# Will this change to a Trainium2 kernel pass its check?

The kernel runs 3 model parts in a row (w2v, aftf, olmo1) on the 8 cores of one Trainium2 chip. It is written with Tile and Bass and kept as a source tree under src/, which a build step joins into one file. The check builds it, runs it in the instruction-level simulator with the race detector on, and compares the outputs with a reference. The source before the change passes.

## The change

~~~diff
--- a/src/common/stores.py
+++ b/src/common/stores.py
@@ -4,8 +4,8 @@
     def parts(rank):
         return [(rows(dst, first, step, 32 * rank, 32), src[32 * h : 32 * h + 32, :]) for h, (first, step) in enumerate(stripes)]
     exchange.to_root(K, dst, parts, K.nc.sync)
-def send_rows(K, dst, src, c=0):
-    exchange.to_root(K, dst, lambda rank: [(dst[32 * rank : 32 * rank + 32, c : c + src.shape[1]], src)], K.nc.scalar)
+def send_rows(K, dst, *pieces):
+    exchange.to_root(K, dst, lambda rank: [(dst[32 * rank : 32 * rank + 32, c : c + src.shape[1]], src) for c, src in pieces], K.nc.scalar)
 def store(K, *moves):
     with K.tc.If(K.rank == 0):
         for dst, src in moves:
--- a/src/olmo1/down.py
+++ b/src/olmo1/down.py
@@ -1,7 +1,7 @@
 from src.common.section import section
-GROUPS = ((0, 3), (3, 4))
+GROUPS = ((0, 2), (2, 3), (3, 4))
 def part(K, ch):
-    nc, a, h = K.nc, K.A, int(ch == 3)
+    nc, a, h = K.nc, K.A, max(ch - 1, 0)
     out = a[f"p3_s{h}"]
     with section(K, f"down_olmo1_{ch}") as s:
         for half, (clock, copy) in enumerate(((s.dve, nc.vector.tensor_copy), (s.act, nc.scalar.copy))):
@@ -43,8 +43,9 @@
             rows = a.half(6 + n0 // 8)[0:32, 0 : 128 * min(8, tiles - n0)]
             for n in range(n0, min(n0 + 8, tiles)):
                 step = nc.tensor.transpose(rows[:, 128 * (n - n0) : 128 * (n - n0) + 128], yT[:, 32 * n : 32 * n + 32], ident[:, :])
-            s.dve.wait(s.pe.tick(step))
-            s.dve.tick(nc.vector.tensor_copy(y[:, 128 * n0 : 128 * n0 + rows.shape[1]], rows))
+            s.act.wait(s.pe.tick(step))
+            s.act.tick(nc.scalar.copy(y[:, 128 * n0 : 128 * n0 + rows.shape[1]], rows))
         s.last(s.pe, parts, res, ident, yT)
-        s.last(s.dve, y, a.pair[2], a.pair[3])
+        s.last(s.dve, yT, a.pair[2])
+        s.last(s.act, y, a.pair[3])
 
--- a/src/olmo1/plan.py
+++ b/src/olmo1/plan.py
@@ -12,14 +12,10 @@
     "sg0": (193 * KB, (128, 256), F32, 16, 16),
     "sg1": (194 * KB, (128, 256), F32, 16, 16),
     "y1T": (66 * KB, (128, 256), BF16, 15, 17),
-    "p3_s0": (102 * KB, (128, 8, 384), BF16, 17, 17),
-    "p3_s1": (114 * KB, (128, 8, 128), BF16, 17, 17),
-    "p3_d0": (127 * KB, (128, 8, 384), BF16, 16, 17),
-    "p3_d1": (133 * KB, (128, 8, 128), BF16, 16, 17),
-    "y3T0": (67 * KB, (128, 384), BF16, 17, 17),
-    "y3T1": (66 * KB + 512, (128, 128), BF16, 17, 17),
-    "y3_0": (121 * KB, (32, 1536), BF16, 17, 17),
-    "y3_1": (124 * KB, (32, 512), BF16, 17, 17),
+    **{f"p3_s{h}": ((102 + o) * KB, (128, 8, n), BF16, 17, 17) for h, (o, n) in enumerate(((0, 256), (4, 128), (6, 128)))},
+    **{f"p3_d{h}": ((127 + o) * KB, (128, 8, n), BF16, 16, 17) for h, (o, n) in enumerate(((0, 256), (4, 128), (6, 128)))},
+    **{f"y3T{h}": (66 * KB + o, (128, n), BF16, 17, 17) for h, (o, n) in enumerate(((512, 256), (1024, 128), (1280, 128)))},
+    **{f"y3_{h}": ((121 + o) * KB, (32, n), BF16, 17, 17) for h, (o, n) in enumerate(((0, 1024), (2, 512), (3, 512)))},
     "vec3": (197 * KB + 320, (128, 16), F32, 0, 15),
     "vec3_b": (197 * KB + 384, (128, 16), BF16, 0, 5),
 }
--- a/src/schedule.py
+++ b/src/schedule.py
@@ -36,26 +36,26 @@
         gather(K, "h0_1", "h0_s")
         both = attend.Attend(K, (w2v.A, w2v.B))
         rest = qkv.Rest(K, load.project(K) + load.kept(K) + load.up(K) + load.down(K) + load.after(K) + aftf_load.positions(K) + aftf_load.after(K) + olmo1_load.vectors(K))
-        attend.steps(K, both, 11, rest, head=lambda s: w2v_enter.tiles(K, s))
+        attend.steps(K, both, 12, rest, head=lambda s: w2v_enter.tiles(K, s))
         scatter(K, "mixA_d", "mixA_s")
-        attend.steps(K, both, 4, rest, loads={0: olmo1_load.gate_up(K, "up_l0", "up_h0", "up_l1")})
+        attend.steps(K, both, 3, rest, kept=attend.FLIPS, loads={0: olmo1_load.gate_up(K, "up_l0", "up_h0", "up_l1")})
         project.matmuls(K, A)
         project.statistics(K, A)
         aftf_load.columns(K)
         project.norm(K, A)
         project.columns(K, A)
         gather(K, "hA_d", "hA_s")
-        attend.steps(K, both, 6, rest)
-        project.bias(K, A)
+        attend.steps(K, both, 5, rest)
         tables.load(K, ACTF.Gelu_apprx_tanh)
         olmo1_load.cast(K)
         mlp.run(K, A, range(4), range(4), dve=False, loads=olmo1_load.gate_up(K, "up_h1") + aftf_load.early(K) + olmo1_load.gate_up(K, "gate_l0"))
         olmo1_fold.run(K, "up", 0)
         olmo1_fold.run(K, "up", 1)
         scatter(K, "pA_d0", "pA_s0")
+        project.bias(K, A)
         mlp.run(K, A, downs=range(4, 8), dve=False)
         pA = scatter(K, "pA_d1", "pA_s1", later=True)
-        attend.steps(K, both, 5, rest, loads={3: aftf_load.late(K, 0)})
+        attend.steps(K, both, 6, rest, loads={4: aftf_load.late(K, 0)})
         pA()
     with exchange.round_of(K, 6, "mixB_d", "x1_d", "hB_d", "mix2_d", "h2_d0", "h2_d1"):
         scatter(K, "mixB_d", "mixB_s")
@@ -107,12 +107,12 @@
         z3()
         scatter(K, "pB_d0", "pB_s0")
         scatter(K, "pB_d1", "pB_s1")
-        stores.send_rows(K, a["y1_root0"], a["y2"][0:32, :])
+        stores.send_rows(K, a["y1_root0"], (0, a["y2"][0:32, :]))
         gateup.quarter(K, 0, olmo1_load.down(K, "dn00", "dn01", "dn10", "dn11"))
         gateup.quarter(K, 1)
         finish.run(K, B)
-    names = ("p2_1_d0", "p2_1_d1", "p3_d0", "p3_d1", "y0_root", "y1_root1", "y2_root")
-    with exchange.round_of(K, 8, *names):
+    names = ("p2_1_d0", "p2_1_d1", "p3_d0", "p3_d1", "p3_d2", "y0_root", "y1_root1", "y2_root")
+    with exchange.round_of(K, 9, *names):
         stores.send_stripes(K, a["y0_root"], w2v.B.stripes, a["yB"])
         gateup.quarter(K, 2)
         gateup.quarter(K, 3)
@@ -124,15 +124,15 @@
         stores.store(K, *stores.stripe_moves(K, a["y0_root"], w2v.B.stripes))
         for c in range(4):
             down.part(K, c)
-            if c > 1:
-                scatter(K, f"p3_d{c - 2}", f"p3_s{c - 2}")
+            if c:
+                scatter(K, f"p3_d{c - 1}", f"p3_s{c - 1}")
         finish.run(K, D)
-        warm.run(K, 8)
-        stores.send_rows(K, a["y1_root1"], a["y2"][32:64, :])
+        stores.send_rows(K, a["y1_root1"], (0, a["y2"][32:64, :]))
         down.total(K, 0)
-        stores.send_rows(K, a["y2_root"], a["y3_0"][:, :], 0)
         down.total(K, 1)
-        stores.send_rows(K, a["y2_root"], a["y3_1"][:, :], 1536)
+        stores.send_rows(K, a["y2_root"], (0, a["y3_0"][:, :]), (1024, a["y3_1"][:, :]))
+        down.total(K, 2)
+        stores.send_rows(K, a["y2_root"], (1536, a["y3_2"][:, :]))
         stores.store(K, (K.outs[1][256:512, :], a["y1_root1"][:, :]))
     stores.store(K, (K.outs[2][:, :], a["y2_root"][:, :]))
 def gather(K, dst, src, later=False):
--- a/src/w2v/attend.py
+++ b/src/w2v/attend.py
@@ -12,7 +12,7 @@
         yield q - g.spans[b][0], q // 256, q % 256 // 32, (stop - q) // 32
         q = stop
 FLIPS = (4, 6)
-BREAK = 3
+BREAK = 2
 class Attend:
     def __init__(self, K, groups):
         self.K, self.s, self.i = K, None, 0
@@ -30,9 +30,9 @@
         return self.todo[i] if 0 <= i < len(self.todo) else None
     def step(self, rest=None):
         K, s, i, n = self.K, self.s, self.i, len(self.todo)
-        if self.at(i - 3):
-            self.copied.append(copy(K, s, self.todo[i - 3], i - 3, *self.flipped[i - 3]))
-        elif 0 <= i - 3 < n:
+        if self.at(i - 4):
+            self.copied.append(copy(K, s, self.todo[i - 4], i - 4, *self.flipped[i - 4]))
+        elif 0 <= i - 4 < n:
             self.copied.append(self.copied[-1])
         if rest:
             rest.go(s, i, 0)
@@ -42,18 +42,19 @@
             self.exps.append(self.exps[-1])
         if rest:
             rest.go(s, i, 1)
-        if self.at(i - 2):
-            self.flipped.append(flip(K, s, i - 2, FLIPS[(i - 2) % 2], self.scaled[i - 2], self.copied[-2:-1]))
-        elif 0 <= i - 2 < n:
-            self.flipped.append((self.flipped[-1][0], FLIPS[(i - 2) % 2]))
+        if self.at(i - 3):
+            self.flipped.append(flip(K, s, i - 3, FLIPS[(i - 3) % 2], self.scaled[i - 3], self.copied[-2:-1]))
+        elif 0 <= i - 3 < n:
+            self.flipped.append((self.flipped[-1][0], FLIPS[(i - 3) % 2]))
         if rest:
             rest.go(s, i, 2)
         if self.at(i - 1):
             self.scaled.append(scale(K, s, i - 1, self.exps[i - 1]))
         elif 0 <= i - 1 < n:
             self.scaled.append(self.scaled[-1])
-        if self.ends(i - 3):
-            self.mixed.append(mix(K, s, *self.todo[i - 3][:2], self.copied[-2:], self.mixed[-1:]))
+        for j, block in ((i - 5, 0), (i - 4, 1)):
+            if self.ends(j) and self.todo[j][1] == block:
+                self.mixed.append(mix(K, s, *self.todo[j][:2], self.copied[-2:], self.mixed[-1:]))
         self.i += 1
 def weigh(K, s, unit, i, pair_free, p_free):
     nc, a = K.nc, K.A
--- a/src/w2v/plan.py
+++ b/src/w2v/plan.py
@@ -52,7 +52,7 @@
     "bd1": (68 * KB, (96, 1024), BF16, 0, 13),
     "st1": (62 * KB + 512, (128, 6, 16), F32, 0, 1),
     "stg1": (197 * KB + 768, (128, 2, 16), F32, 4, 13),
-    "att1": (63 * KB, (128, 24, 4), F32, 2, 6),
+    "att1": (63 * KB, (128, 22, 4), F32, 2, 6),
     "zg": (64 * KB, (96, 1024), BF16, 4, 7),
 }
 
--- a/src/w2v/qkv.py
+++ b/src/w2v/qkv.py
@@ -39,8 +39,8 @@
     return cols.rearrange("p (i two) -> p i two", two=2)[:, :, odd]
 class Rest:
     CHUNKS = {2: (2, 1), 3: (2, 1), 4: (2, 1), 5: (2, 1), 8: (1, 1), 9: (1, 0), 12: (0, 1), 13: (0, 1), 14: (0, 1)}
-    WARM = {0: 3, 1: 7, 6: 2, 7: 2, 20: 4, 21: 3, 22: 3, 23: 3, 24: 2}
-    NEEDS = (5, 10, 11, 16)
+    WARM = {0: 3, 1: 7, 6: 2, 7: 2, 19: 4, 20: 3, 21: 3, 22: 3, 23: 2}
+    NEEDS = (5, 10, 11, 15)
     def __init__(self, K, loads):
         self.K, self.h0, self.h1, self.marks, self.loads = K, K.A["h0_0"], K.A["h0_1"], [], loads
         self.free = {5: [], 7: []}
~~~

## Review

The change reorders the attention pipeline in src/w2v/attend.py, splits the down projection of src/olmo1/down.py in three groups, moves tiles in src/olmo1/plan.py and shrinks att1 in src/w2v/plan.py. Which lines of src/w2v/attend.py decide the waits between weigh, scale, flip, copy and mix, and how are lists such as copied and flipped indexed?

~~~text
$ cat -n src/w2v/attend.py | sed -n '1,80p'
1	from src.common.section import section
2	from src.common.types import ACTF, ALU, AX
3	from src.w2v.config import BLOCK
4	from src.w2v.load import BV
5	def units(g, b):
6	    q0, n = g.spans[b]
7	    return [(g, b, e, q0 + 128 * i, 128 * i) for i in range(n // 128) for e in range(2)] + [(g, b, None, q0 + n - 64, n - 64)]
8	def pieces(g, b):
9	    q, end = g.spans[b][0], sum(g.spans[b])
10	    while q < end:
11	        stop = min(end, (q // 256 + 1) * 256)
12	        yield q - g.spans[b][0], q // 256, q % 256 // 32, (stop - q) // 32
13	        q = stop
14	FLIPS = (4, 6)
15	BREAK = 3
16	class Attend:
17	    def __init__(self, K, groups):
18	        self.K, self.s, self.i = K, None, 0
19	        first, second = ([u for b in range(2) for u in units(g, b)] for g in groups)
20	        self.todo = first + [None] * BREAK + second
21	        self.exps, self.scaled, self.flipped, self.copied, self.mixed = [], [], [], [], []
22	    def into(self, s):
23	        self.s = s
24	    def ends(self, i):
25	        if not 0 <= i < len(self.todo) or not self.todo[i]:
26	            return False
27	        after = self.todo[i + 1] if i + 1 < len(self.todo) else None
28	        return not after or after[:2] != self.todo[i][:2]
29	    def at(self, i):
30	        return self.todo[i] if 0 <= i < len(self.todo) else None
31	    def step(self, rest=None):
32	        K, s, i, n = self.K, self.s, self.i, len(self.todo)
33	        if self.at(i - 3):
34	            self.copied.append(copy(K, s, self.todo[i - 3], i - 3, *self.flipped[i - 3]))
35	        elif 0 <= i - 3 < n:
36	            self.copied.append(self.copied[-1])
37	        if rest:
38	            rest.go(s, i, 0)
39	        if self.at(i):
40	            self.exps.append(weigh(K, s, self.todo[i], i, self.exps[-2:-1], [m for m, _ in self.flipped[i - 4 : i - 3]]))
41	        elif i < n:
42	            self.exps.append(self.exps[-1])
43	        if rest:
44	            rest.go(s, i, 1)
45	        if self.at(i - 2):
46	            self.flipped.append(flip(K, s, i - 2, FLIPS[(i - 2) % 2], self.scaled[i - 2], self.copied[-2:-1]))
47	        elif 0 <= i - 2 < n:
48	            self.flipped.append((self.flipped[-1][0], FLIPS[(i - 2) % 2]))
49	        if rest:
50	            rest.go(s, i, 2)
51	        if self.at(i - 1):
52	            self.scaled.append(scale(K, s, i - 1, self.exps[i - 1]))
53	        elif 0 <= i - 1 < n:
54	            self.scaled.append(self.scaled[-1])
55	        if self.ends(i - 3):
56	            self.mixed.append(mix(K, s, *self.todo[i - 3][:2], self.copied[-2:], self.mixed[-1:]))
57	        self.i += 1
58	def weigh(K, s, unit, i, pair_free, p_free):
59	    nc, a = K.nc, K.A
60	    g, b, e, q0, _ = unit
61	    q, pair, p, att = a["q" + g.name], a.pair[i % 2], a[f"p{i % 4}"], a["att1"]
62	    st = att[:, i, :]
63	    s.pe.wait(*pair_free)
64	    for half in range(2):
65	        c = BLOCK * b + 320 * half
66	        for e1 in (0, 1) if e is None else (e,):
67	            rows, kT = slice(64 * e1, 64 * e1 + 64), a[f"kT{e1}"]
68	            out, cols = (pair[rows, half, 0:320], slice(q0, q0 + 64)) if e is None else (pair[:, half, 0:320], slice(q0, q0 + 128))
69	            step = nc.tensor.matmul(out, lhsT=q[:, cols], rhs=kT[:, c : c + 320], start=True, stop=True)
70	    s.dve.wait(s.pe.tick(step))
71	    top = s.dve.tick(nc.vector.tensor_reduce(out=st[:, 0:1], in_=pair[:, :, 0:320], axis=AX.XY, op=ALU.max, negate=True))
72	    s.act.wait(top, *p_free)
73	    out = p[:, :].rearrange("p (h c) -> p h c", h=2)
74	    s.last(s.pe, q, a["kT0"], a["kT1"])
75	    s.last(s.act, pair, att, p)
76	    return s.act.tick(nc.scalar.activation(out=out, in_=pair[:, :, 0:320], func=ACTF.Exp, bias=st[:, 0:1], scale=1.0, accum_out=st[:, 1:2]))
77	def scale(K, s, i, ready):
78	    nc, p, att = K.nc, K.A[f"p{i % 4}"], K.A["att1"]
79	    st = att[:, i, :]
80	    s.dve.wait(ready)
~~~

In the old src/w2v/attend.py, weigh writes p{i % 4} after flipped[i - 4], pair[i % 2] after exps[-2:-1], and att1 is indexed by i. Changed flip(i - 3) waits copied[-2:-1], which is copied[i - 5]. Which bytes and engines do flip, copy and mix use, and what does steps do between sections?

~~~text
$ cat -n src/w2v/attend.py | sed -n '77,156p'
77	def scale(K, s, i, ready):
78	    nc, p, att = K.nc, K.A[f"p{i % 4}"], K.A["att1"]
79	    st = att[:, i, :]
80	    s.dve.wait(ready)
81	    s.dve.wait(s.dve.tick(nc.vector.reciprocal(st[:, 2:3], st[:, 1:2])))
82	    s.last(s.dve, p, att)
83	    return s.dve.tick(nc.vector.tensor_scalar(out=p[:, :], in0=p[:, :], scalar1=st[:, 2:3], scalar2=None, op0=ALU.mult))
84	def flip(K, s, i, bank, ready, bank_free):
85	    nc, p, ps = K.nc, K.A[f"p{i % 4}"], K.A.half(bank)
86	    s.pe.wait(ready, *bank_free)
87	    for r in range(5):
88	        step = nc.tensor.transpose(ps[:, 128 * r : 128 * r + 128], p[:, 128 * r : 128 * r + 128], K.A["ident"][:, :])
89	    s.last(s.pe, p, K.A["ident"], K.A.pair[bank // 2])
90	    return s.pe.tick(step), bank
91	def copy(K, s, unit, i, ready, bank):
92	    nc, a = K.nc, K.A
93	    _, b, e, _, c = unit
94	    cols = a.half(bank)[:, 0:640].rearrange("p (r t) -> p r t", r=5)
95	    clock, put = (s.dve, nc.vector.tensor_copy) if i % 4 == 3 else (s.act, nc.scalar.copy)
96	    clock.wait(ready)
97	    for e1 in (0, 1) if e is None else (e,):
98	        pT, n = a[f"pT{2 * b + e1}"], 64 if e is None else 128
99	        step = put(pT[:, :, c : c + n], cols[:, :, 64 * e1 : 64 * e1 + 64] if e is None else cols)
100	        s.last(clock, pT, a.pair[bank // 2])
101	    return clock.tick(step)
102	def mix(K, s, g, b, ready, bank_free):
103	    nc, a, n = K.nc, K.A, g.spans[b][1]
104	    out, mixed = a.bank(5)[:, 0:n], a[f"mix{g.name}_s"]
105	    s.pe.wait(*ready, *bank_free)
106	    for r in range(5):
107	        for e in range(2):
108	            rows, pT = slice(64 * e, 64 * e + 64), a[f"pT{2 * b + e}"]
109	            step = nc.tensor.matmul(out[rows, :], lhsT=a["v"][:, 5 * b + r, rows], rhs=pT[:, r, 0:n], start=r == 0, stop=r == 4)
110	            s.last(s.pe, pT, a["v"])
111	    s.dve.wait(s.pe.tick(step))
112	    for c, h, s0, ns in pieces(g, b):
113	        dst, src = mixed[:, s0 : s0 + ns, 32 * h : 32 * h + 32], out[:, c : c + 32 * ns].rearrange("p (s i) -> p s i", i=32)
114	        step = nc.vector.tensor_scalar(out=dst, in0=src, scalar1=a["vec1"][:, BV : BV + 1], scalar2=None, op0=ALU.add)
115	    s.last(s.dve, mixed, a["vec1"], a.pair[2])
116	    return s.dve.tick(step)
117	def steps(K, attend, n, rest=None, kept=FLIPS[:1], head=None, loads={}):
118	    with section(K, f"attend{attend.i}") as s:
119	        if head:
120	            head(s)
121	        attend.into(s)
122	        for i in range(n):
123	            attend.step(rest)
124	            if i in loads:
125	                K.stream.put(K, s, loads[i], (s.pe, s.pe.n))
126	    assert len(attend.copied) == len(attend.flipped) or attend.flipped[-1][1] in kept, "the transposes of a paused unit would be lost"
~~~

Flip i - 3 lands in bank 4 or 6, copy runs on the act or, at i % 4 == 3, the dve engine, and mix uses bank 5 with copied[-2:]. The lists above show copied, flipped and the assertion on kept in steps. Which phases of src/schedule.py stand between the attention parts, before and after the paused transposes?

~~~text
$ cat -n src/schedule.py | sed -n '1,80p'
1	from src.aftf import enter, mix, near
2	from src.aftf import groups as aftf_groups
3	from src.aftf import load as aftf_load
4	from src.aftf import plan as aftf_plan
5	from src.common import arena, consts, exchange, finish, mlp, project, stores, tables, warm
6	from src.common.context import Kernel
7	from src.common.types import ACTF
8	from src.olmo1 import down, gateup
9	from src.olmo1 import enter as olmo1_enter
10	from src.olmo1 import fold as olmo1_fold
11	from src.olmo1 import load as olmo1_load
12	from src.olmo1 import plan as olmo1_plan
13	from src.w2v import attend, load, qkv
14	from src.w2v import enter as w2v_enter
15	from src.w2v import config as w2v
16	from src.w2v import plan as w2v_plan
17	from src.w2v.groups import GROUP
18	PLAN = {**consts.PLAN, **w2v_plan.PLAN, **aftf_plan.PLAN, **olmo1_plan.PLAN}
19	def run(tc, ins, outs):
20	    nc = tc.nc
21	    with nc.sbuf_tensor("arena", [128, arena.SIZE // 4], arena.F32) as slab:
22	        K = Kernel(tc, ins, outs, arena.Arena(nc, slab, PLAN))
23	        with tc.manual_schedule():
24	            stages(K)
25	def stages(K):
26	    a, load_ = K.A, K.stream.issue
27	    A, B, (C, D), P = GROUP["A"], GROUP["B"], aftf_groups.STRIPES, aftf_groups.PROJECT
28	    load_(K, "first", load.first(K))
29	    load.entered(K)
30	    consts.make(K)
31	    qkv.zeros(K)
32	    load_(K, "late_rows", load.late_rows(K) + aftf_load.rows(K))
33	    K.read_rank()
34	    with exchange.round_of(K, 5, "h0_1", "mixA_d", "hA_d", "pA_d0", "pA_d1"):
35	        w2v_enter.rows_first(K)
36	        gather(K, "h0_1", "h0_s")
37	        both = attend.Attend(K, (w2v.A, w2v.B))
38	        rest = qkv.Rest(K, load.project(K) + load.kept(K) + load.up(K) + load.down(K) + load.after(K) + aftf_load.positions(K) + aftf_load.after(K) + olmo1_load.vectors(K))
39	        attend.steps(K, both, 11, rest, head=lambda s: w2v_enter.tiles(K, s))
40	        scatter(K, "mixA_d", "mixA_s")
41	        attend.steps(K, both, 4, rest, loads={0: olmo1_load.gate_up(K, "up_l0", "up_h0", "up_l1")})
42	        project.matmuls(K, A)
43	        project.statistics(K, A)
44	        aftf_load.columns(K)
45	        project.norm(K, A)
46	        project.columns(K, A)
47	        gather(K, "hA_d", "hA_s")
48	        attend.steps(K, both, 6, rest)
49	        project.bias(K, A)
50	        tables.load(K, ACTF.Gelu_apprx_tanh)
51	        olmo1_load.cast(K)
52	        mlp.run(K, A, range(4), range(4), dve=False, loads=olmo1_load.gate_up(K, "up_h1") + aftf_load.early(K) + olmo1_load.gate_up(K, "gate_l0"))
53	        olmo1_fold.run(K, "up", 0)
54	        olmo1_fold.run(K, "up", 1)
55	        scatter(K, "pA_d0", "pA_s0")
56	        mlp.run(K, A, downs=range(4, 8), dve=False)
57	        pA = scatter(K, "pA_d1", "pA_s1", later=True)
58	        attend.steps(K, both, 5, rest, loads={3: aftf_load.late(K, 0)})
59	        pA()
60	    with exchange.round_of(K, 6, "mixB_d", "x1_d", "hB_d", "mix2_d", "h2_d0", "h2_d1"):
61	        scatter(K, "mixB_d", "mixB_s")
62	        finish.run(K, A, ("stg2", 0))
63	        warm.run(K, 9)
64	        enter.run(K, a["yA"])
65	        project.columns(K, aftf_groups.ENTER)
66	        x1 = gather(K, "x1_d", "x1_s", later=True)
67	        enter.residual(K, a["yA"])
68	        project.matmuls(K, B)
69	        near.weigh(K)
70	        project.statistics(K, B)
71	        near.flip(K)
72	        project.norm(K, B)
73	        project.columns(K, B)
74	        x1()
75	        gather(K, "hB_d", "hB_s")
76	        project.bias(K, B)
77	        mix.run(K, olmo1_load.gate_up(K, "gate_h0"))
78	        scatter(K, "mix2_d", "mix2_s")
79	        olmo1_fold.run(K, "gate", 0)
80	        tables.load(K, ACTF.Gelu_apprx_tanh)
~~~

The diff gives GROUPS three entries and moves the last PSUM copy from dve to act. What does the whole of src/olmo1/down.py do, in part and in total, with p3_s, p3_d, y3T, y3_ and the banks?

~~~text
$ cat -n src/olmo1/down.py | sed -n '1,55p'
1	from src.common.section import section
2	GROUPS = ((0, 3), (3, 4))
3	def part(K, ch):
4	    nc, a, h = K.nc, K.A, int(ch == 3)
5	    out = a[f"p3_s{h}"]
6	    with section(K, f"down_olmo1_{ch}") as s:
7	        for half, (clock, copy) in enumerate(((s.dve, nc.vector.tensor_copy), (s.act, nc.scalar.copy))):
8	            ps = a.bank(2 * half + ch % 2)
9	            for n in range(2):
10	                cols = slice(512 * ch + 128 * (2 * half + n), 512 * ch + 128 * (2 * half + n) + 128)
11	                for j in range(8):
12	                    dn, hid = a[f"dn{j // 4}{j // 2 % 2}"], a[f"hid3_s{j // 2}"]
13	                    step = nc.tensor.matmul(ps[:, 256 * n : 256 * n + 256], lhsT=dn[:, j % 2, cols], rhs=hid[:, j % 2, :], start=j == 0, stop=j == 7)
14	                    s.last(s.pe, dn, hid)
15	            clock.wait(s.pe.tick(step))
16	            c = 128 * (ch - GROUPS[h][0]) + 64 * half
17	            dst = out[:, :, c : c + 64].rearrange("p s (n t) -> p n s t", n=2)
18	            s.free(clock.tick(copy(dst, ps.rearrange("p (n s t) -> p n s t", n=2, s=8))), out, a.pair[half])
19	def residual(K):
20	    nc, a = K.nc, K.A
21	    ps = a.half(6)[:, 0:256]
22	    with section(K, "residual_olmo1") as s:
23	        for n in range(8):
24	            step = nc.tensor.transpose(ps[:, 32 * n : 32 * n + 32], a["y2"][0:32, 128 * n : 128 * n + 128], a["ident"][0:32, 0:32])
25	        s.act.wait(s.pe.tick(step))
26	        s.act.tick(nc.scalar.copy(a["y1T"][:, :], ps))
27	        s.last(s.pe, a["y2"], a["ident"])
28	        s.last(s.act, a["y1T"], a.pair[3])
29	def total(K, h):
30	    nc, a, (c0, c1) = K.nc, K.A, GROUPS[h]
31	    parts, res, yT, y, ident = a[f"p3_d{h}"], a["y1T"], a[f"y3T{h}"], a[f"y3_{h}"], a["ident"]
32	    tiles = 4 * (c1 - c0)
33	    with section(K, f"total_olmo1_{h}") as s:
34	        ps = a.bank(4)[:, 0 : 32 * tiles]
35	        for n in range(0, tiles, 4):
36	            c = 32 * ((4 * c0 + n) % 8)
37	            nc.tensor.matmul(ps[:, 32 * n : 32 * n + 128], lhsT=ident[:, :], rhs=res[:, c : c + 128], start=True, stop=False)
38	            for r in range(8):
39	                step = nc.tensor.matmul(ps[:, 32 * n : 32 * n + 128], lhsT=ident[:, :], rhs=parts[:, r, 32 * n : 32 * n + 128], start=False, stop=r == 7)
40	        s.dve.wait(s.pe.tick(step))
41	        s.pe.wait(s.dve.tick(nc.vector.tensor_copy(yT[:, :], ps)))
42	        for n0 in range(0, tiles, 8):
43	            rows = a.half(6 + n0 // 8)[0:32, 0 : 128 * min(8, tiles - n0)]
44	            for n in range(n0, min(n0 + 8, tiles)):
45	                step = nc.tensor.transpose(rows[:, 128 * (n - n0) : 128 * (n - n0) + 128], yT[:, 32 * n : 32 * n + 32], ident[:, :])
46	            s.dve.wait(s.pe.tick(step))
47	            s.dve.tick(nc.vector.tensor_copy(y[:, 128 * n0 : 128 * n0 + rows.shape[1]], rows))
48	        s.last(s.pe, parts, res, ident, yT)
49	        s.last(s.dve, y, a.pair[2], a.pair[3])
~~~

The diff gives new offsets for p3_s, p3_d, y3T and y3_. Which other tiles of src/olmo1/plan.py lie near 66 KB, 102 KB, 121 KB and 127 KB, with which lives?

~~~text
$ cat -n src/olmo1/plan.py | sed -n '1,50p'
1	from src.common.types import BF16, F32
2	KB = 1024
3	AT = {"gate_l0": (0, 3, 16), "gate_l1": (8, 4, 16), "up_l0": (46, 3, 16), "up_l1": (54, 3, 16), "up_h0": (26, 3, 6), "up_h1": (34, 6, 6), "gate_h0": (181, 10, 11), "gate_h1": (70, 13, 15)}
4	DOWN = {"dn00": (70, 16), "dn01": (78, 13), "dn10": (165, 16), "dn11": (26, 16)}
5	PLAN = {
6	    **{n: (o * KB, (128, 4, 1024), BF16, since, until) for n, (o, since, until) in AT.items()},
7	    **{n: (o * KB, (128, 2, 2048), BF16, since, 17) for n, (o, since) in DOWN.items()},
8	    **{f"ft{i}": ((16 + 2 * i) * KB, (128, 1024), BF16, 6, 15) for i in range(2)},
9	    "z3_s": (67 * KB, (128, 8, 32), BF16, 15, 16),
10	    "z3_d": (135 * KB, (128, 8, 256), BF16, 11, 16),
11	    **{f"hid3_s{q}": ((62 + q) * KB, (128, 2, 256), BF16, 16, 17) for q in range(4)},
12	    "sg0": (193 * KB, (128, 256), F32, 16, 16),
13	    "sg1": (194 * KB, (128, 256), F32, 16, 16),
14	    "y1T": (66 * KB, (128, 256), BF16, 15, 17),
15	    "p3_s0": (102 * KB, (128, 8, 384), BF16, 17, 17),
16	    "p3_s1": (114 * KB, (128, 8, 128), BF16, 17, 17),
17	    "p3_d0": (127 * KB, (128, 8, 384), BF16, 16, 17),
18	    "p3_d1": (133 * KB, (128, 8, 128), BF16, 16, 17),
19	    "y3T0": (67 * KB, (128, 384), BF16, 17, 17),
20	    "y3T1": (66 * KB + 512, (128, 128), BF16, 17, 17),
21	    "y3_0": (121 * KB, (32, 1536), BF16, 17, 17),
22	    "y3_1": (124 * KB, (32, 512), BF16, 17, 17),
23	    "vec3": (197 * KB + 320, (128, 16), F32, 0, 15),
24	    "vec3_b": (197 * KB + 384, (128, 16), BF16, 0, 5),
25	}
~~~

The diff shrinks att1 to 22 entries, at 63 KB. Which tiles of src/w2v/plan.py lie around the attention tiles p0 to p3, pT and the mixes?

~~~text
$ cat -n src/w2v/plan.py | sed -n '1,75p'
1	from src.common.types import BF16, F32
2	KB = 1024
3	PLAN = {
4	    **{f"xt{t}": ((46 + 2 * t) * KB, (128, 1024), BF16, 0, 0) for t in range(5)},
5	    "xe1": (56 * KB, (80, 1024), BF16, 0, 0),
6	    "sq": (147 * KB + 512, (128, 4, 1024), BF16, 0, 0),
7	    "h0_s": (58 * KB, (128, 8, 80), BF16, 0, 1),
8	    "h0_0": (0, (128, 8, 640), BF16, 0, 2),
9	    "h0_1": (10 * KB, (128, 8, 640), BF16, 0, 2),
10	    "wq1": (121 * KB, (128, 8, 128), BF16, 0, 2),
11	    "wk1": (123 * KB, (128, 8, 128), BF16, 0, 2),
12	    "wv1": (125 * KB, (128, 8, 128), BF16, 0, 2),
13	    "vT": (190 * KB, (128, 640), BF16, 1, 2),
14	    "qA": (135 * KB, (128, 512), BF16, 0, 6),
15	    "qB": (136 * KB, (128, 768), BF16, 0, 6),
16	    "kT0": (137 * KB + 512, (128, 1280), BF16, 0, 6),
17	    "kT1": (156 * KB + 256, (128, 1280), BF16, 0, 7),
18	    "v": (140 * KB, (128, 10, 128), BF16, 0, 6),
19	    "p0": (142 * KB + 512, (128, 640), BF16, 2, 6),
20	    "p1": (142 * KB + 1792, (128, 640), BF16, 2, 6),
21	    "p2": (142 * KB + 3072, (128, 640), BF16, 2, 6),
22	    "p3": (142 * KB + 4352, (128, 640), BF16, 2, 6),
23	    **{f"pT{i}": ((181 * KB, 147 * KB + 512)[i // 2] + 4480 * (i % 2), (128, 5, 448), BF16, 2, 6) for i in range(4)},
24	    "wo1": (70 * KB, (128, 8, 1024), BF16, 0, 7),
25	    "wup1": (86 * KB, (128, 8, 512), BF16, 0, 9),
26	    "wdn1": (94 * KB, (128, 4, 1024), BF16, 0, 11),
27	    "xA": (102 * KB, (64, 1024), F32, 0, 8),
28	    "xB": (106 * KB, (96, 1024), F32, 0, 13),
29	    "xAb": (110 * KB, (64, 1024), BF16, 0, 5),
30	    "xBb": (195 * KB, (96, 1024), BF16, 0, 9),
31	    "mixA_s": (114 * KB, (128, 8, 64), BF16, 2, 4),
32	    "mixA_d": (115 * KB, (128, 8, 64), BF16, 0, 4),
33	    "mixB_s": (116 * KB, (128, 8, 96), BF16, 3, 7),
34	    "mixB_d": (117 * KB + 512, (128, 8, 96), BF16, 0, 7),
35	    "hA_s": (121 * KB, (128, 8, 64), BF16, 4, 6),
36	    "hB_s": (122 * KB, (128, 8, 96), BF16, 7, 9),
37	    "hA_d": (127 * KB, (128, 8, 512), BF16, 0, 6),
38	    "hB_d": (143 * KB, (128, 8, 768), BF16, 7, 9),
39	    "hidA": (159 * KB, (128, 4, 512), BF16, 6, 6),
40	    "hidB": (159 * KB, (128, 4, 768), BF16, 9, 11),
41	    **{f"pA_s{h}": (165 * KB + 4096 * h, (128, 8, 256), BF16, 6, 7) for h in range(2)},
42	    **{f"pA_d{h}": (173 * KB + 4096 * h, (128, 8, 256), BF16, 0, 8) for h in range(2)},
43	    **{f"pB_s{h}": (181 * KB + 6144 * h, (128, 8, 384), BF16, 12, 13) for h in range(2)},
44	    **{f"pB_d{h}": (143 * KB + 6144 * h, (128, 8, 384), BF16, 11, 13) for h in range(2)},
45	    "yA": (193 * KB, (64, 1024), BF16, 8, 10),
46	    "yB": (195 * KB, (96, 1024), BF16, 13, 14),
47	    "rows0": (22 * KB, (1, 2304), BF16, 0, 0),
48	    "rows1": (27 * KB, (1, 2688), BF16, 0, 1),
49	    "vec0": (198 * KB + 576, (128, 18), F32, 0, 2),
50	    "vec1": (197 * KB, (128, 40), F32, 0, 13),
51	    "bo1": (66 * KB, (1, 1024), BF16, 0, 7),
52	    "bd1": (68 * KB, (96, 1024), BF16, 0, 13),
53	    "st1": (62 * KB + 512, (128, 6, 16), F32, 0, 1),
54	    "stg1": (197 * KB + 768, (128, 2, 16), F32, 4, 13),
55	    "att1": (63 * KB, (128, 24, 4), F32, 2, 6),
56	    "zg": (64 * KB, (96, 1024), BF16, 4, 7),
57	}
~~~

The diff moves copy from i - 3 to i - 4 and mix from i - 3 to i - 5 for block 0 and i - 4 for block 1, but the spans of the two groups stay unseen; src/w2v/attend.py imports from src/w2v/config.py. Which block spans do groups A and B get there, and thus which unit ends each block?

~~~text
$ cat -n src/w2v/config.py | sed -n '1,40p'
1	from dataclasses import dataclass
2	from concourse import bass
3	D, HEADS, HD, HID = 1024, 16, 64, 4096
4	BLOCK, BLOCKS, TOKENS = 640, 2, 1280
5	EPS = 1e-5
6	@dataclass(frozen=True)
7	class Group:
8	    name: str
9	    stripes: tuple
10	    spans: tuple
11	    @property
12	    def tokens(self):
13	        return 256 * len(self.stripes)
14	    @property
15	    def mine(self):
16	        return 32 * len(self.stripes)
17	A = Group("A", ((1, 2), (513, 2)), ((0, 320), (320, 192)))
18	B = Group("B", ((0, 2), (512, 2), (1024, 1)), ((0, 320), (320, 448)))
19	def rows(ap, first, step, start, n):
20	    if step == 1:
21	        return ap[bass.ds(start + first, n), :]
22	    return ap.rearrange("(n two) d -> n two d", two=2)[bass.ds(start + first // 2, n), first % 2, :]
~~~

The schedule runs project.matmuls, statistics, norm and columns for A while a transpose of unit 11 stays paused in bank 6 under the change. Which banks do the functions of src/common/project.py write, bias included?

~~~text
$ cat -n src/common/project.py | sed -n '1,80p'
1	from src.common import norms
2	from src.common.section import section
3	from src.common.types import ACTF, ALU
4	def matmuls(K, p, loads=()):
5	    nc, a, T = K.nc, K.A, p.T
6	    mix, ws = a[p.mix], [a[n] for n in p.w]
7	    with section(K, "project_" + p.x) as s:
8	        for half, bank in enumerate(p.halves):
9	            ps, cols = a.bank(bank)[0:T, :], slice(512 * half, 512 * half + 512)
10	            if p.bias_row:
11	                nc.tensor.matmul(ps, lhsT=a["ones"][0:1, 0:T], rhs=a[p.bias_row][0:1, cols], start=True, stop=False)
12	                s.last(s.pe, a["ones"], a[p.bias_row])
13	            for r in range(8):
14	                mm = nc.tensor.matmul(ps, lhsT=mix[:, r, :], rhs=ws[r * len(ws) // 8][:, r % (8 // len(ws)), cols], start=r == 0 and not p.bias_row, stop=r == 7)
15	                if half == r == 0:
16	                    K.stream.put(K, s, loads, s.pe.tick(mm))
17	            s.free(s.pe.tick(mm), a.pair[bank // 2])
18	        s.last(s.pe, mix, *ws)
19	def statistics(K, p):
20	    nc, a, T = K.nc, K.A, p.T
21	    x, xb, sc = a[p.x], a[p.xb], a[p.scratch][0:T, p.row, :]
22	    with section(K, "stats_" + p.x) as s:
23	        for half, bank in enumerate(p.halves):
24	            ps, cols = a.bank(bank), slice(512 * half, 512 * half + 512)
25	            s.dve.wait(s.dve.tick(nc.vector.tensor_tensor(out=x[:, cols], in0=xb[:, cols], in1=ps[0:T, :], op=ALU.add)))
26	            s.last(s.dve, a.pair[bank // 2])
27	            ready = s.dve.tick(nc.vector.bn_stats(out=sc[:, 2 + 6 * half : 8 + 6 * half], in_=x[:, cols]))
28	        norms.rstd(s, nc, sc, p.eps, a["power"][0:T, 0:1], norms.mean_var(s, nc, sc, ready))
29	        s.last(s.dve, x, xb)
30	        s.last(s.pool, a["power"], a[p.scratch])
31	def norm(K, p):
32	    nc, a, T = K.nc, K.A, p.T
33	    x, z, sc = a[p.x], a[p.z], a[p.scratch][0:T, p.row, :]
34	    with section(K, "norm_" + p.x) as s:
35	        s.dve.tick(norms.normalize(nc, z[0:T, :], x[:, :], sc))
36	        s.last(s.dve, x, z, a[p.scratch])
37	def bias(K, p):
38	    x, after = K.A[p.x], K.A[p.after]
39	    with section(K, "bias_" + p.x) as s:
40	        s.pool.tick(K.nc.gpsimd.tensor_tensor(out=x[:, :], in0=x[:, :], in1=after[0 : p.T, :], op=ALU.add))
41	        s.last(s.pool, x, after)
42	def columns(K, p, loads=()):
43	    nc, a, T = K.nc, K.A, p.T
44	    z, h, vec = a[p.z], a[p.h], a[p.vec]
45	    with section(K, "columns_" + p.h) as s:
46	        for half, clock in enumerate((s.dve, s.act)):
47	            ps, chunks = a.half(p.banks[half]), (range(5), range(5, 8))[half]
48	            for i, k in enumerate(chunks):
49	                x = z[p.at : p.at + T, :].rearrange("p (f k) -> p f k", k=8)[:, :, k]
50	                step = nc.tensor.transpose(ps[:, T * i : T * i + T], x, a["ident"][p.at : p.at + T, p.at : p.at + T])
51	            full = s.pe.tick(step)
52	            clock.wait(full)
53	            if half:
54	                K.stream.put(K, s, loads, full)
55	            for i, k in enumerate(chunks):
56	                g, b = vec[:, p.gain + k : p.gain + k + 1], vec[:, p.bias + k : p.bias + k + 1]
57	                out, in_ = h[:, k, :], ps[:, T * i : T * i + T]
58	                if half:
59	                    step = nc.scalar.activation(out=out, in_=in_, func=ACTF.Identity, bias=b, scale=g)
60	                else:
61	                    step = nc.vector.tensor_scalar(out=out, in0=in_, scalar1=g, scalar2=b, op0=ALU.mult, op1=ALU.add)
62	            clock.tick(step)
63	            s.last(clock, h, vec, a.pair[p.banks[half] // 2])
64	        s.last(s.pe, z, a["ident"])
~~~

The attention and down code open a section and call s.last; the down code also calls s.free. How does src/common/section.py order one section after the next?

~~~text
$ cat -n src/common/section.py | sed -n '1,80p'
1	from contextlib import contextmanager
2	ENGINES = ("tensor", "scalar", "vector", "gpsimd")
3	def whole(t):
4	    return t[tuple(slice(None) for _ in t.shape)]
5	class Clock:
6	    def __init__(self, section, engine, sem):
7	        self.section, self.engine, self.sem, self.n, self.seen = section, engine, sem, 0, {}
8	    def tick(self, step):
9	        step.then_inc(self.sem, 1)
10	        self.n += 1
11	        return self, self.n
12	    def wait(self, *marks):
13	        for clock, n in marks:
14	            if clock.section is self.section and self.seen.get(clock, 0) < n:
15	                self.seen[clock] = n
16	                self.engine.wait_ge(clock.sem, n)
17	class Section:
18	    def __init__(self, nc, sems, done):
19	        self.done, self.at_end, self.loads = done, {}, {}
20	        self.sp = Clock(self, nc.sync, None)
21	        self.clocks = [Clock(self, getattr(nc, e), sem) for e, sem in zip(ENGINES, sems)]
22	        self.pe, self.act, self.dve, self.pool = self.clocks
23	    def free(self, mark, *tensors):
24	        self.done.setdefault((mark[0].sem, mark[1]), []).extend(map(whole, tensors))
25	    def last(self, clock, *tensors):
26	        for t in tensors:
27	            self.at_end[clock, t.name] = t
28	    def close(self):
29	        for (clock, _), t in self.at_end.items():
30	            self.free((clock, clock.n), t)
31	        for c in self.clocks:
32	            if c.n:
33	                self.done.setdefault((c.sem, c.n), [])
34	@contextmanager
35	def section(K, name):
36	    done = {}
37	    with K.nc.named_scope(name), K.tc.tile_critical(name=name, done=done):
38	        s = Section(K.nc, K.sems, done)
39	        yield s
40	        s.close()
~~~

The schedule moves project.bias behind the first mlp.run of A. Which banks and tiles does src/common/mlp.py use, and does its down part read what bias writes?

~~~text
$ cat -n src/common/mlp.py | sed -n '1,80p'
1	from src.common.section import section
2	from src.common.types import ACTF
3	def chunks(T):
4	    n = 8 if 8 * T <= 512 else 4
5	    return [(r, n) for r in range(0, 8, n)]
6	class Banks:
7	    def __init__(self, K, s):
8	        self.K, self.s, self.i, self.emptied = K, s, 0, []
9	    def take(self, n):
10	        self.s.pe.wait(*self.emptied[-2:-1] if self.i > 1 else ())
11	        self.i += 1
12	        return self.K.A.bank(6 + (self.i - 1) % 2)[:, 0:n]
13	    def give(self, mark):
14	        self.emptied.append(mark)
15	        return mark
16	def up(K, s, p, banks, tiles):
17	    nc, a, T = K.nc, K.A, p.T
18	    h, w, hid = a[p.hd], a[p.wup], a[p.hid]
19	    for j in tiles:
20	        for r0, nr in chunks(T):
21	            ps = banks.take(nr * T)
22	            for k in range(8):
23	                cols = h[:, r0 : r0 + nr, T * k : T * k + T]
24	                mm = nc.tensor.matmul(ps, lhsT=w[:, k, 128 * j : 128 * j + 128], rhs=cols, start=k == 0, stop=k == 7)
25	            s.act.wait(s.pe.tick(mm))
26	            b, out = a[p.vec][:, p.bup + j : p.bup + j + 1], hid[:, j, r0 * T : r0 * T + nr * T]
27	            s.last(s.pe, h, w)
28	            s.last(s.act, hid, a[p.vec], a.pair[3])
29	            banks.give(s.act.tick(nc.scalar.activation(out=out, in_=ps, func=ACTF.Gelu_apprx_tanh, bias=b)))
30	            yield
31	def down(K, s, p, banks, tiles, dve=True):
32	    nc, a, T = K.nc, K.A, p.T
33	    w, hid = a[p.wdn], a[p.hid]
34	    ready = banks.emptied[-1:]
35	    s.pe.wait(*banks.emptied[-2 * len(chunks(T)) : -len(chunks(T))])
36	    for j in tiles:
37	        for r0, nr in chunks(T):
38	            ps = banks.take(nr * T)
39	            for k in range(4):
40	                s.pe.wait(*ready if k == 3 else ())
41	                mm = nc.tensor.matmul(ps, lhsT=w[:, k, 128 * j : 128 * j + 128], rhs=hid[:, k, r0 * T : r0 * T + nr * T], start=k == 0, stop=k == 3)
42	            e, copy = (s.dve, nc.vector.tensor_copy) if dve and banks.i % 2 == 0 else (s.act, nc.scalar.copy)
43	            e.wait(s.pe.tick(mm))
44	            out = a[f"{p.ps}{j // 4}"]
45	            s.last(s.pe, w, hid)
46	            s.last(e, out, a.pair[3])
47	            banks.give(e.tick(copy(out[:, r0 : r0 + nr, T * (j % 4) : T * (j % 4) + T], ps.rearrange("p (s t) -> p s t", t=T))))
48	            yield
49	def run(K, p, ups=(), downs=(), loads=(), dve=True):
50	    a = K.A
51	    with section(K, f"mlp_{p.hid}_{len(ups)}{len(downs)}") as s:
52	        banks = Banks(K, s)
53	        for steps in (up(K, s, p, banks, ups), down(K, s, p, banks, downs, dve)):
54	            for _ in steps:
55	                if banks.i == 1:
56	                    K.stream.put(K, s, loads, (s.pe, 1))
~~~

Waits on marks of an earlier section are dropped in src/common/section.py line 14; each section hands Tile its tensors and marks in done. The spans (0, 320), (320, 192), (0, 320), (320, 448) give 8 units for A and 12 for B. Hazards named: the flip of unit 11 kept in bank 6 during project A, copy of unit 3 before mix, free p tiles, p3 bytes 106 to 110 KB, a later bias. Which banks has src/w2v/groups.py for A?

~~~text
$ cat -n src/w2v/groups.py | sed -n '1,10p'
1	from types import SimpleNamespace
2	from src.w2v.config import A, B, EPS
3	from src.w2v.load import BM, BUP, GM
4	def names(g, banks):
5	    n = g.name
6	    return SimpleNamespace(
7	        T=g.mine, mix=f"mix{n}_d", w=("wo1",), bias_row="bo1", halves=((0, 2), (6, 7))["AB".index(n)], xb=f"x{n}b", x="x" + n, z="zg", h=f"h{n}_s", scratch="stg1", row="AB".index(n), vec="vec1", gain=GM, bias=BM, eps=EPS,
8	        after="bd1", banks=banks, hd=f"h{n}_d", wup="wup1", hid="hid" + n, bup=BUP, wdn="wdn1", ps=f"p{n}_s", pd=f"p{n}_d", y="y" + n, at=0,
9	    )
10	GROUP = {"A": names(A, (5, 7)), "B": names(B, (4, 5))}
~~~

Group A has halves (0, 2) and column banks (5, 7), so these write neither bank 6 nor bank 4. Does aftf_load.columns, which also runs between the attention parts, write bank 6?

~~~text
$ cat -n src/aftf/load.py | sed -n '1,32p'
1	from src.aftf.config import BA, BK, BM, BQ, BUP, BV, GA, GM
2	from src.common import vectors
3	from src.common.section import section
4	from src.common.stream import blocked, folded
5	ROWS = ({"g_a": 0, "b_a": 1024, "b_q": 2048, "b_k": 2176, "b_v": 2304}, {"g_m": 0, "b_m": 1024, "b_mup": 2048})
6	COLUMNS = (((GA, 0, 8, 8), (BA, 1024, 8, 8), (BQ, 2048, 1, 1), (BK, 2176, 1, 1), (BV, 2304, 1, 1)), ((GM, 0, 8, 8), (BM, 1024, 8, 8), (BUP, 2048, 1, 4)))
7	def rows(K):
8	    return [vectors.row(K, f"rows2{i}", "aftf_" + n, c) for i in range(2) for n, c in ROWS[i].items()]
9	def columns(K):
10	    nc, a = K.nc, K.A
11	    with section(K, "vectors_aftf") as s:
12	        ps, c = a.bank(5)[:, 0:39], ROWS[0]["b_k"]
13	        for i in range(2):
14	            step = vectors.flip(K, ps, a[f"rows2{i}"], COLUMNS[i])
15	        s.dve.wait(s.pe.tick(step))
16	        nc.vector.tensor_copy(a["bkrow"][:, :], a["rows20"][:, c : c + 128])
17	        s.dve.tick(nc.vector.tensor_copy(a["vec2"][:, 0:39], ps))
18	        s.last(s.pe, a["rows20"], a["rows21"], a["ones"])
19	        s.last(s.dve, a["rows20"], a["bkrow"], a["vec2"], a.pair[2])
20	def after(K):
21	    return [(K.A[n], K.A[n][:, :], K.ins["aftf_" + src][:].unsqueeze(0).broadcast_to([64, 1024])) for n, src in (("bo2", "b_o"), ("bd2", "b_mdown"))]
22	def positions(K):
23	    return [blocked(K, "pos", "aftf_pos")]
24	def early(K):
25	    return [folded(K, f"w{n}2", "aftf_w_" + n) for n in "kvq"]
26	def up(K):
27	    return [folded(K, "wup2", "aftf_w_mup")]
28	def down(K):
29	    return [blocked(K, "wdn2", "aftf_w_mdown")]
30	def late(K, half):
31	    t, src = K.A["wo2" + "ab"[half]], K.ins["aftf_w_o"][512 * half : 512 * half + 512, :].rearrange("(k p) n -> p k n", p=128)
32	    return [(t, t[:, :, :], src)]
~~~

aftf columns use bank 5. Does the check of the changed kernel agree with the order worked through?

## Verdict

1. Attention now flips at i-3, copies at i-4 and mixes at i-5 or i-4. Units: 8 for A, 2 empty, 12 for B (config.py 17-18), so 22 indices fit att1, and the last mix is at step 25 of 0..25.
2. Heaviest risk: of the copies, mix of block 0 waits only for copied[-2:], while the DVE copy of unit 3 is older. The flip of unit 5 already made PE wait for copied[3] at step 8; mix runs at step 9. For B, the flip of unit 13 waits for copied[11]. Closed.
3. Weigh(10) takes p2 after flipped[6]; flips 10 and 11 reuse banks after the mix at step 11 waited for copies 6 and 7. Closed.
4. The flip of unit 11 stays in bank 6 over project A, which uses banks 0, 2, 5, 7, and aftf columns, bank 5. Flip 16 in bank 4 meets mlp banks 6, 7. Closed.
5. mixA ends at step 11, before its scatter.
6. p3, y3T and y3_ bytes are disjoint at stage 17; widths and columns agree. DVE and ACT marks in total cover pairs 2 and 3.
7. Later bias only adds to xA before finish.

Forecast: passes.

## The check

~~~text
tile_stack_w2v_aftf_olmo1.py: 39 modules, 1450 lines
Relative error of output 0 in the simulator: 3.680e-03
Relative error of output 1 in the simulator: 4.888e-03
Relative error of output 2 in the simulator: 5.939e-03
1 passed
~~~

## What the pass rests on

The check passed with nine transfers in the last round. In src/w2v/attend.py the flip at step i reuses the bank that copy(i - 5) read one step before. Does the kernel fail when PE no longer waits for that copy?

In src/w2v/attend.py, flip waits for bank_free, which is copied[i - 5] under the change, before PE transposes into the PSUM bank that this copy read at step i - 1. The mark ready comes from scale at step i - 2, and weigh(i) waits for exps[i - 2], both issued before that copy. Without bank_free, the flip of unit 4 at step 7 is not ordered after the ACT copy of unit 2 out of bank 4, issued at step 6. The race detector should name a PE write of pair2 against an ACT read.

~~~diff
--- a/src/w2v/attend.py
+++ b/src/w2v/attend.py
@@ -84,7 +84,7 @@
     return s.dve.tick(nc.vector.tensor_scalar(out=p[:, :], in0=p[:, :], scalar1=st[:, 2:3], scalar2=None, op0=ALU.mult))
 def flip(K, s, i, bank, ready, bank_free):
     nc, p, ps = K.nc, K.A[f"p{i % 4}"], K.A.half(bank)
-    s.pe.wait(ready, *bank_free)
+    s.pe.wait(ready)
     for r in range(5):
         step = nc.tensor.transpose(ps[:, 128 * r : 128 * r + 128], p[:, 128 * r : 128 * r + 128], K.A["ident"][:, :])
     s.last(s.pe, p, K.A["ident"], K.A.pair[bank // 2])
~~~

The report should likely fall in section attend0: a PE transpose of flip (src/w2v/attend.py line 89 or near) into pair2 against the ACT copy that still reads bank 4 of that pair.

~~~text
tile_stack_w2v_aftf_olmo1.py: 39 modules, 1450 lines
E   concourse.bass_interp.WorkerRaceCondition: Worker process crashed during simulation: 1 (exit code 1), 2 (exit code 1), 3 (exit code 1), 4 (exit code 1), 5 (exit code 1), 6 (exit code 1), 7 (exit code 1), 8 (exit code 1)
E   Worker 1 raised bass_rust.PsumBankConflict: PSUM bank conflict (core 0): PE WRITE(pair2) and the earlier Activation READ(pair2) both use PSUM bank 4, partitions 0-31, and nothing orders them: the earlier instruction is Activation instruction #45 and engine PE is only synchronized with Activation instructions through #44. Two engines may not access one 2048-byte PSUM bank within the same 32-partition quadrant at the same time, reads included and whether or not their bytes overlap (here partitions 0-127 on Activation and 0-127 on PE): the bank is one single-ported RAM per partition and the hardware does not arbitrate. On trn2 the NEFF runs to completion and NRT reports TRAINIUM_NC_ERROR_TYPE_PSUM_COLLISION (NRT_EXEC_COMPLETED_WITH_ERR, code 1004), a colliding read can return corrupted data and a colliding Activation or DVE write is mostly dropped; measured for every pairing of a PE write, an Activation read or write and a DVE read or write in one block, clean across quadrants and across banks. Order the two with a semaphore wait, or put them on different banks. (neuron-cc's schedul
E   Prior Instruction I-860 : ACT TensorCopy wait:S[steps_tensor]>=35 out=[dt.bfloat16@timed_kernel/pT0_122_set+128:[[2240, 128], [448, 5], [1, 128]]] in=[dt.bfloat16@pair2_set:[[2048, 128], [1, 640]]]  update:S[steps_scalar]++1 layer=timed_kernel/attend0
E   Current Instruction I-892 :  PE Matmult wait:S[steps_vector]>=60 out=[dt.bfloat16@pair2_set:[[2048, 128], [1, 128]]] in=[dt.bfloat16@timed_kernel/ident_94_set:[[128, 128], [1, 128]], dt.bfloat16@timed_kernel/p0_118_set:[[640, 128], [1, 128]]] start_tensor_calc=True stop_tensor_calc=True is_transpose=True tile_size=(128, 128) tile_position=(0, 0)  layer=timed_kernel/attend0
E   Prior READ AP: PhysicalAccessPattern(ap=[[2048, 128], [1, 640]], offset=0, dtype=dt.bfloat16, dynamic_ap_info=None, memref='pair2', memsetref='pair2_set', shape_register=None, bass_ap=None)
E   Current WRITE AP: PhysicalAccessPattern(ap=[[2048, 128], [1, 128]], offset=0, dtype=dt.bfloat16, dynamic_ap_info=None, memref='pair2', memsetref='pair2_set', shape_register=None, bass_ap=None)
E   Prior Instruction Traceback:
E     File "test_sim_stack_w2v_aftf_olmo1.py", line 1161, in test_tile_stack_w2v_aftf_olmo1
E       _rtest()
E     File "test_sim_stack_w2v_aftf_olmo1.py", line 867, in test_tile_stack_w2v_aftf_olmo1
E       _ret = tile_stack_w2v_aftf_olmo1_kernel(tc, ins, outs)
E     File "src/main.py:6, in tile_stack_w2v_aftf_olmo1_kernel
E       schedule__run(tc, ins, outs)
E     File "src/schedule.py:24, in schedule__run
E       schedule__stages(K)
E     File "src/schedule.py:39, in schedule__stages
E       w2v_attend__steps(K, both, 12, rest, head=lambda s: w2v_enter__tiles(K, s))
E     File "src/w2v/attend.py:124, in w2v_attend__steps
E       attend.step(rest)
E     File "src/w2v/attend.py:34, in step
E       self.copied.append(w2v_attend__copy(K, s, self.todo[i - 4], i - 4, *self.flipped[i - 4]))
E     File "src/w2v/attend.py:100, in w2v_attend__copy
E       step = put(pT[:, :, c : c + n], cols[:, :, 64 * e1 : 64 * e1 + 64] if e is None else cols)
E   Current Instruction Traceback:
E     File "test_sim_stack_w2v_aftf_olmo1.py", line 1161, in test_tile_stack_w2v_aftf_olmo1
E       _rtest()
E     File "test_sim_stack_w2v_aftf_olmo1.py", line 867, in test_tile_stack_w2v_aftf_olmo1
E       _ret = tile_stack_w2v_aftf_olmo1_kernel(tc, ins, outs)
E     File "src/main.py:6, in tile_stack_w2v_aftf_olmo1_kernel
E       schedule__run(tc, ins, outs)
E     File "src/schedule.py:24, in schedule__run
E       schedule__stages(K)
E     File "src/schedule.py:39, in schedule__stages
E       w2v_attend__steps(K, both, 12, rest, head=lambda s: w2v_enter__tiles(K, s))
E     File "src/w2v/attend.py:124, in w2v_attend__steps
E       attend.step(rest)
E     File "src/w2v/attend.py:46, in step
E       self.flipped.append(w2v_attend__flip(K, s, i - 3, w2v_attend__FLIPS[(i - 3) % 2], self.scaled[i - 3], self.copied[-2:-1]))
E     File "src/w2v/attend.py:89, in w2v_attend__flip
E       step = nc.tensor.transpose(ps[:, 128 * r : 128 * r + 128], p[:, 128 * r : 128 * r + 128], K.A["ident"][:, :])
E   (The other workers' errors are in this exception's `raised`, and on stderr.)
1 failed
~~~

## Why

In src/w2v/attend.py, flips alternate between banks 4 and 6. At step 7 the flip of unit 4 writes bank 4, which the ACT copy of unit 2, issued at step 6, reads. In the changed source that passed, the flip's wait on copied[-2:-1] orders PE after that copy within section attend0. With the wait removed, worker 1 raised PsumBankConflict there: PE's transpose from p0 into pair2 was unordered with the ACT copy into pT0. This bears out that wait alone; the runs do not isolate the moved mixes, the transposes kept in bank 6 or the nine transfers.

To carry away: before and after the change, flip was handed the second-newest entry of copied, once it held two, to wait for and the check passed; the changed version without that wait failed.

Read before the verdict: src/w2v/attend.py:1-80, src/w2v/attend.py:77-156, src/schedule.py:1-80, src/olmo1/down.py:1-55, src/olmo1/plan.py:1-50, src/w2v/plan.py:1-75, src/w2v/config.py:1-40, src/common/project.py:1-80, src/common/section.py:1-80, src/common/mlp.py:1-80, src/w2v/groups.py:1-10, src/aftf/load.py:1-32.
